# Will this change to a Trainium2 kernel pass its check?

The kernel runs 3 model parts in a row (whispe, codegen350, persimmon) on the 8 cores of one Trainium2 chip. It is written with Tile and Bass and kept as a source tree under src/, which a build step joins into one file. The check builds it, runs it in the instruction-level simulator with the race detector on, and compares the outputs with a reference. The source before the change passes.

## The change

~~~diff
--- a/src/common/softmax.py
+++ b/src/common/softmax.py
@@ -14,7 +14,7 @@
 class Pipeline:
     def __init__(self, env, pool, scores, turns, p, pt):
         self.env, self.pool = env, pool
-        self.scores, self.turns, self.p, self.pt, self.n = scores, turns, p, pt, 0
+        self.scores, self.turns, self.p, self.pt, self.n, self.due = scores, turns, p, pt, 0, []
     def score(self, u):
         nc, c = self.env.nc, self.env.consts
         u.s = self.scores.take([P, u.keys], F32)
@@ -45,7 +45,11 @@
         if self.n % 2:
             nc.scalar.copy(u.pt[:], turned[:])
         else:
-            nc.vector.tensor_copy(u.pt[:], turned[:])
+            self.due.append((u.pt, turned))
+    def copy_due(self):
+        for out, src in self.due:
+            self.env.nc.vector.tensor_copy(out[:], src[:])
+        self.due = []
     def mix(self, u):
         for rt in range(u.tiles):
             self.env.nc.tensor.matmul(u.out()[u.e, :], u.v[:, rt, u.e], u.pt[:, rt, :], start=rt == 0, stop=rt == u.tiles - 1)
@@ -58,6 +62,7 @@
                 self._warm(warm, i)
             if 0 <= i + 1 < n:
                 self.exp(units[i + 1])
+            self.copy_due()
             if 0 <= i < n:
                 self.divide(units[i])
             for u in late:
~~~

## Review

The diff defers the vector copy of turned into u.pt to a list that copy_due drains before divide. What order do score, exp, divide, the transposition and mix have in the whole of src/common/softmax.py, and which units are drained when?

~~~text
$ cat -n src/common/softmax.py | sed -n '1,80p'
1	from src.common.env import ACT, ALU, AXIS, BF16, F32, P
2	CHUNK = 512
3	def place_queries(env, layer, tokens):
4	    out = []
5	    for h in range(2):
6	        out.append(env.arena.place(f"{layer}.q{h}", [P, tokens], BF16))
7	        env.nc.gpsimd.memset(out[h][(1 - h) * P // 2 : (2 - h) * P // 2, :], 0.0)
8	    return out
9	class Unit:
10	    def __init__(self, q, k, v, head, head_dim, qt, keys, causal, out, urgent=False):
11	        self.q, self.k, self.v, self.qt, self.keys, self.causal, self.out, self.urgent = q, k, v, qt, keys, causal, out, urgent
12	        self.e = slice(head * head_dim, (head + 1) * head_dim)
13	        self.tiles = keys // P
14	class Pipeline:
15	    def __init__(self, env, pool, scores, turns, p, pt):
16	        self.env, self.pool = env, pool
17	        self.scores, self.turns, self.p, self.pt, self.n = scores, turns, p, pt, 0
18	    def score(self, u):
19	        nc, c = self.env.nc, self.env.consts
20	        u.s = self.scores.take([P, u.keys], F32)
21	        for a in range(0, u.keys, CHUNK):
22	            z = min(u.keys, a + CHUNK)
23	            last = u.causal and z == u.keys
24	            nc.tensor.matmul(u.s[:, a:z], u.q[:, u.qt * P : (u.qt + 1) * P], u.k[:, a:z], start=True, stop=not last, skip_group_check=u.causal)
25	        if u.causal:
26	            nc.tensor.matmul(u.s[:, u.keys - P :], c.ident[:], c.mask[:], start=False, stop=True, skip_group_check=True)
27	    def exp(self, u):
28	        nc = self.env.nc
29	        low, total, inv = (self.pool.tile([P, 1], F32, name=f"sm_{n}", bufs=3) for n in ("low", "sum", "inv"))
30	        nc.vector.reduce_max(low[:], u.s[:], axis=AXIS.X, negate=True)
31	        u.p = self.p.take([P, u.keys], BF16)
32	        nc.scalar.activation(u.p[:], u.s[:], ACT.Exp, bias=low[:], accum_out=total[:])
33	        u.total, u.inv = total, inv
34	    def divide(self, u):
35	        nc = self.env.nc
36	        nc.vector.reciprocal(u.inv[:], u.total[:])
37	        nc.gpsimd.tensor_scalar(u.p[:], u.p[:], u.inv[:], 1.0, op0=ALU.mult, op1=ALU.mult)
38	    def turn(self, u):
39	        nc = self.env.nc
40	        turned = self.turns.take([P, u.tiles, P], BF16)
41	        for rt in range(u.tiles):
42	            nc.tensor.transpose(turned[:, rt, :], u.p[:, rt * P : (rt + 1) * P], self.env.consts.ident[:])
43	        u.pt = self.pt.take([P, u.tiles, P], BF16)
44	        self.n += 1
45	        if self.n % 2:
46	            nc.scalar.copy(u.pt[:], turned[:])
47	        else:
48	            nc.vector.tensor_copy(u.pt[:], turned[:])
49	    def mix(self, u):
50	        for rt in range(u.tiles):
51	            self.env.nc.tensor.matmul(u.out()[u.e, :], u.v[:, rt, u.e], u.pt[:, rt, :], start=rt == 0, stop=rt == u.tiles - 1)
52	    def run(self, units, after, warm=None):
53	        n, late = len(units), []
54	        for i in range(-2, n + 2):
55	            if i + 2 < n:
56	                self.score(units[i + 2])
57	            if i < 1:
58	                self._warm(warm, i)
59	            if 0 <= i + 1 < n:
60	                self.exp(units[i + 1])
61	            if 0 <= i < n:
62	                self.divide(units[i])
63	            for u in late:
64	                after(u)
65	            late = []
66	            if 0 <= i - 1 < n:
67	                self.turn(units[i - 1])
68	            if 0 <= i - 2:
69	                self.mix(units[i - 2])
70	                late = [units[i - 2]]
71	            if late and (late[0].urgent or i == n + 1):
72	                after(late.pop())
73	            if i > 0:
74	                self._warm(warm, i)
75	            yield i
76	    def _warm(self, warm, i):
77	        self.env.consts.warm(self.env, (warm or {}).get(i, 0), self.turns.next())
~~~

The lines show unit j turned at iteration j+1 and mixed at j+2, so copy_due falls before mix; but lines 73-74 call _warm, which gets self.turns.next(), between turn and the drain. What does consts.warm write into the bank handed to it?

~~~text
$ cat -n src/common/consts.py | sed -n '1,50p'
1	from concourse.masks import make_causal_mask, make_identity
2	from src.common.env import ALU, BF16, F32, P
3	MASKED = -1e30
4	class Consts:
5	    def __init__(self, env, pool):
6	        nc, self.pool = env.nc, pool
7	        self.ident = pool.tile([P, P], BF16, name="ident")
8	        make_identity(nc, self.ident[:])
9	        self.mask = pool.tile([P, P], BF16, name="causal")
10	        make_causal_mask(nc, self.mask[:], mask_val=MASKED)
11	        self.ones = pool.tile([P, P], BF16, name="ones")
12	        nc.vector.memset(self.ones[:], 1.0)
13	        self.zeros = pool.tile([P, 512], BF16, name="zeros")
14	        nc.vector.memset(self.zeros[:], 0.0)
15	        self.spare, self.one = (pool.tile([P, 1], F32, name=n) for n in ("spare", "one"))
16	        nc.vector.memset(self.one[:], 1.0)
17	        self.minus_half = pool.tile([P, 4], F32, name="minus_half")
18	        nc.vector.memset(self.minus_half[:], -0.5)
19	    def warm(self, env, n, bank=7):
20	        ps = env.arena.bank(bank, [P, 512], F32, "warm") if n else None
21	        for _ in range(n):
22	            env.nc.tensor.matmul(ps[:], self.zeros[:, :P], self.zeros[:], start=True, stop=True)
23	    def table(self, env, func):
24	        env.nc.scalar.activation(self.spare[:], self.minus_half[:, :1], func, scale=0.0, bias=self.one[:])
25	    def probe(self, env, ap, bank=7):
26	        ps = env.arena.bank(bank, [P, ap.shape[1]], F32, "probe")
27	        return env.nc.tensor.matmul(ps[:], self.ident[:], ap, start=True, stop=True)
28	def make_pair_swap(env, pool, ident, heads, head_dim, rotated):
29	    nc = env.nc
30	    swap = pool.tile([P, P], BF16, name="pair_swap")
31	    nc.vector.memset(swap[:], 0.0)
32	    for h in range(heads):
33	        span = slice(h * head_dim, h * head_dim + rotated)
34	        src = ident[:, span].rearrange("p (j two) -> p j two", two=2)
35	        dst = swap[:, span].rearrange("p (j two) -> p j two", two=2)
36	        nc.vector.tensor_copy(dst[:, :, 1], src[:, :, 0])
37	        nc.vector.tensor_scalar(dst[:, :, 0], src[:, :, 1], -1.0, None, op0=ALU.mult)
38	    return swap
~~~

Line 77 of softmax.py passes self.turns.next() to warm, and lines 20, 31, 40 and 43 use take on scores, p, turns and pt. Where are next and take defined, and where are they called throughout src/?

~~~text
$ grep -rnE 'def next|def take|\.next\(|\.take\(|Pipeline\(|Ring\(|\.warm\(' src
src/schedule.py:28:        env.consts.warm(env, 26)
src/schedule.py:81:    env.consts.warm(env, 8, 5)
src/schedule.py:86:    env.consts.warm(env, 3, 5)
src/schedule.py:132:    env.consts.warm(env, 3, 7)
src/schedule.py:134:    env.consts.warm(env, 3, 7)
src/schedule.py:152:        finish[0].take(half)
src/schedule.py:155:    env.consts.warm(env, 3, 7)
src/schedule.py:156:    finish[1].take(0)
src/schedule.py:157:    env.consts.warm(env, 6, 7)
src/schedule.py:158:    finish[1].take(1)
src/common/arena.py:44:    def next(self):
src/common/arena.py:46:    def take(self, shape, dtype):
src/common/arena.py:47:        first = self.next()
src/common/arena.py:53:    def take(self, shape, dtype):
src/common/stream.py:9:    def take(self, n):
src/common/stream.py:37:                self._paced(s.take(depth), done)
src/common/stream.py:40:                (sem,) = s.take(1)
src/common/mlp.py:7:        ps = banks.take([P, SPAN], F32)
src/common/mlp.py:19:            ps = self.open.get(pair) or self.banks.take([P, 2, SPAN], F32)
src/common/softmax.py:20:        u.s = self.scores.take([P, u.keys], F32)
src/common/softmax.py:31:        u.p = self.p.take([P, u.keys], BF16)
src/common/softmax.py:40:        turned = self.turns.take([P, u.tiles, P], BF16)
src/common/softmax.py:43:        u.pt = self.pt.take([P, u.tiles, P], BF16)
src/common/softmax.py:77:        self.env.consts.warm(self.env, (warm or {}).get(i, 0), self.turns.next())
src/whispe/norm_in.py:27:        self.turned = [self.banks.take([P, C.KT // 2, C.SPAN], BF16) for _ in range(2)]
src/whispe/norm_in.py:29:            env.consts.warm(env, warm)
src/whispe/attention.py:7:    rings = (Ring(a, [f"w.{n}{i}" for i in range(k)]) for n, k in (("p", 4), ("pt", 3)))
src/whispe/attention.py:8:    pipe = Pipeline(env, pool, Banks(a, (0, 2), "w_s"), Banks(a, (4,), "w_t"), *rings)
src/whispe/qkv.py:12:        ps = self.banks.take([P, C.SPAN], F32)
src/whispe/qkv.py:23:        ps = self.banks.take([P, 2, P], F32)
src/persimmon/finish.py:9:def take_residual(env, st):
src/persimmon/finish.py:19:    def take(self, half):
src/codegen350/attention.py:7:    rings = (Ring(a, [f"c.{n}{i}" for i in range(2)]) for n in ("p", "pt"))
src/codegen350/attention.py:8:    pipe = Pipeline(env, pool, Banks(a, (0, 1), "c_s"), Banks(a, (2,), "c_t"), *rings)
src/codegen350/qkv.py:10:        ps = self.banks.take([P, C.SPAN], F32)
~~~

consts.py lines 19-22 show warm placing a zero matmul tile in the bank it is given, when n is nonzero; whispe/attention.py line 8 gives turns the one bank 4 and codegen350 line 8 gives it bank 2. Following next and take: where does arena.bank place a tile?

~~~text
$ cat -n src/common/arena.py | sed -n '1,65p'
1	from concourse import mybir
2	BANK, FLOAT32 = 2048, mybir.dt.float32
3	BLOCKS = range(3)
4	def _row(base, *items):
5	    out = {}
6	    for name, size in items:
7	        out[name] = (base, size)
8	        base += size
9	    return out
10	def _end(row):
11	    return max(a + n for a, n in row.values())
12	_W1 = _row(0, ("w.w_k", 2048), ("w.w_q", 2048), ("w.w_v", 2048), ("w.w_o", 16384), ("w.w_up", 8192), ("w.w_down", 8192))
13	_W2 = _row(_end(_W1), ("c.w_kqv", 6144), ("c.w_o", 2048), ("c.w_up", 8192), ("c.w_down", 8192))
14	_W3 = _row(_end(_W2), ("p.w_up", 32768), ("p.w_down", 32768))
15	_HID = _row(0, *[(f"w.hid{b}", 2048) for b in BLOCKS])
16	_P_ACT = _row(_W1["w.w_o"][0], ("p.hid", 4096), ("p.xn_own", 512), ("p.twice", 1024))
17	_IN = _row(_end(_W3), ("in.mix0", 1024), ("in.mix1", 512), *[(f"in.h{b}", 4096) for b in BLOCKS], *[(f"in.parts{b}", 4096) for b in BLOCKS], ("in.cols", 1024))
18	_FRONT = _row(_end(_IN), *[(f"w.x{t}", 2048) for t in range(6)], ("w.q0", 1536), ("w.q1", 1536), ("w.k", 1536), ("w.v", 1536), ("w.h", 12288))
19	_SOFT = _row(_end(_IN), *[(f"w.p{i}", 1536) for i in range(4)], *[(f"w.pt{i}", 1536) for i in BLOCKS])
20	_C_ACT = _row(_end(_IN), ("c.h_own", 1024), ("c.resid", 2048), ("c.q0", 1024), ("c.q1", 1024), ("c.k", 1024), ("c.v", 1024), ("c.mix", 1024), ("c.hid", 4096),
21	              *[(f"c.p{i}", 1024) for i in range(2)], *[(f"c.pt{i}", 1024) for i in range(2)], ("c.y1", 1024))
22	_TABLES = _row(_FRONT["w.h"][0], ("c.wide", 2048))
23	_PART = _row(_FRONT["w.h"][0], ("part0", 4096), ("part1", 4096), ("w.rows", 2048), ("c.rows", 2048))
24	_P_PART = _row(_PART["part0"][0], ("part00", 2048), ("part01", 2048), ("part10", 2048), ("part11", 2048))
25	_BACK = _row(_end(_FRONT), ("w.mix0", 1024), ("w.mix1", 512), ("w.x1", 3072), *[(f"w.h2_own{b}", 512) for b in BLOCKS], ("w.y0", 1536), ("w.own", 2048))
26	_P_BACK = _row(_end(_FRONT), ("p.x_flat", 1024), ("p.y2", 1024), ("p.pos0", 1024), ("p.pos1", 1024))
27	PLAN = {**_W1, **_W2, **_W3, **_HID, **_P_ACT, **_IN, **_FRONT, **_SOFT, **_C_ACT, **_TABLES, **_PART, **_P_PART, **_BACK, **_P_BACK}
28	class Arena:
29	    def __init__(self, env, stack):
30	        self.sbuf = stack.enter_context(env.tc.tile_pool(name="arena", bufs=1))
31	        self.psum = stack.enter_context(env.tc.psum_pool(name="banks", bufs=1))
32	    def place(self, name, shape, dtype):
33	        at, size = PLAN[name]
34	        n = {"bfloat16": 2, "float32": 4}[dtype.name]
35	        for d in shape[1:]:
36	            n *= d
37	        assert n <= size, (name, n, size)
38	        return self.sbuf.tile(list(shape), dtype, name=name.replace(".", "_"), offset=at)
39	    def bank(self, first, shape, dtype, name):
40	        return self.psum.tile(list(shape), dtype, name=name, tag=f"bank{first}_{name}", offset=first * BANK)
41	class Banks:
42	    def __init__(self, arena, firsts, name):
43	        self.arena, self.firsts, self.name, self.n = arena, firsts, name, 0
44	    def next(self):
45	        return self.firsts[self.n % len(self.firsts)]
46	    def take(self, shape, dtype):
47	        first = self.next()
48	        self.n += 1
49	        return self.arena.bank(first, shape, dtype, self.name)
50	class Ring:
51	    def __init__(self, arena, names):
52	        self.arena, self.names, self.n = arena, names, 0
53	    def take(self, shape, dtype):
54	        self.n += 1
55	        return self.arena.place(self.names[(self.n - 1) % len(self.names)], shape, dtype)
~~~

Following line 8 of whispe/attention.py, where a Pipeline is built with bank 4 alone for turns: which warm counts per iteration are handed to run, and how is out placed?

~~~text
$ cat -n src/whispe/attention.py | sed -n '1,60p'
1	from src.common.arena import Banks, Ring
2	from src.common.env import ALU, F32, P
3	from src.common.softmax import Pipeline, Unit
4	from src.whispe import config as C
5	def attention(env, st, pool, order):
6	    a, nc, box = env.arena, env.nc, env.exchange.inbox
7	    rings = (Ring(a, [f"w.{n}{i}" for i in range(k)]) for n, k in (("p", 4), ("pt", 3)))
8	    pipe = Pipeline(env, pool, Banks(a, (0, 2), "w_s"), Banks(a, (4,), "w_t"), *rings)
9	    units, banks, left = [], {}, [4, 2]
10	    for qt in order:
11	        for h in range(C.HEADS_HERE):
12	            units.append(Unit(st.q[h], st.k, st.v, h, C.HEAD_DIM, qt, C.TOKENS, False, lambda qt=qt: mixed(qt), h and qt in (order[3], order[-1])))
13	    def mixed(qt):
14	        if qt not in banks:
15	            banks[qt] = a.bank(6, [P, P], F32, "w_m")
16	        return banks[qt]
17	    def after(u):
18	        if u.e.start == 0:
19	            return
20	        g, b, first = u.qt // 4, u.qt // 2 % 2, u.qt % 2 * 4
21	        out, src = st.mix[g][:, first : first + 4, b * C.BLOCK : (b + 1) * C.BLOCK], mixed(u.qt)[:].rearrange("p (s i) -> p s i", s=4)
22	        nc.vector.tensor_scalar(out, src, st.cols.col("b_v"), None, op0=ALU.add)
23	        left[g] -= 1
24	        if not left[g]:
25	            env.exchange.scatter(box.mix[g][:], st.mix[g][:].rearrange("p s i -> p (s i)"))
26	    return pipe.run(units, after, {-1: 3, 0: 5, **{i: 1 for i in range(1, 13)}})
~~~

Following line 8 of codegen350/attention.py, the other place that builds a Pipeline, with bank 2 alone for turns: which warm counts does it hand to run?

~~~text
$ cat -n src/codegen350/attention.py | sed -n '1,60p'
1	from src.common.arena import Banks, Ring
2	from src.common.env import F32, P
3	from src.common.softmax import Pipeline, Unit
4	from src.codegen350 import config as C
5	def attention(env, st, pool, blocks):
6	    a, nc = env.arena, env.nc
7	    rings = (Ring(a, [f"c.{n}{i}" for i in range(2)]) for n in ("p", "pt"))
8	    pipe = Pipeline(env, pool, Banks(a, (0, 1), "c_s"), Banks(a, (2,), "c_t"), *rings)
9	    units, banks = [], {}
10	    for b in blocks:
11	        for qt in (2 * b + 1, 2 * b):
12	            for h in range(C.HEADS_HERE):
13	                units.append(Unit(st.q[h], st.k, st.v, h, C.HEAD_DIM, qt, (qt + 1) * P, True, lambda qt=qt: mixed(qt), h == 1))
14	    def mixed(qt):
15	        if qt // 2 not in banks:
16	            banks[qt // 2] = a.bank(3, [P, 2, P], F32, "c_m")
17	        return banks[qt // 2][:, qt % 2, :]
18	    def after(u):
19	        if u.e.start:
20	            nc.vector.tensor_copy(st.mix[:, u.qt * P : (u.qt + 1) * P], u.out())
21	    return pipe.run(units, after, {-1: 2, 0: 2})
~~~

The lines show next does not advance, so warm places a tile at bank 4 (arena.py 44-45, 40), and whispe line 26 asks one warm matmul for iterations 1 to 12; unit 1 (n=2) is turned at 2 and drained at 3. Codegen350 has counts at -1 and 0 alone. What does the Tile library do when a tile is accessed after an overlapping one with an explicit offset was placed?

~~~text
$ grep -rnE 'overlap|released|overwritten|stale|offset=|def release|evict' docs
(library or docs, not printed)
~~~

Which file and lines of the library source decide what an explicit offset in a pool does with older tiles that share its bytes, and how later accesses to them are treated?

~~~text
$ grep -rnE '[Oo]verlap.*(tile|pool)|(tile|pool).*overlap|released|TileRelease|stale|[Dd]eadlock|after.*release' lib/concourse
(library or docs, not printed)
~~~

The library grep pointed to the deadlock report of lib/concourse/tile_scheduler.py from line 95 and did not decide it; the docs grep pointed to docs/trainium-docs/programming-models/02-tile.md, lines 29, 36 and 48. What does that page say of an older tile read after an overlapping tile was written, and of slots reused?

~~~text
$ cat -n docs/trainium-docs/programming-models/02-tile.md | sed -n '20,80p'
(library or docs, not printed)
~~~

In whispe the warm tile lies on bank 4 between the deferred reads. Which places in src/ call attention, set the order of query tiles, and interleave other work or place tiles by bank?

~~~text
$ grep -rnE 'attention\(|order|HEADS_HERE =|\.bank\(|Banks\(|manual_schedule|TileContext' src
src/schedule.py:8:from src.common.order import chain, drain, play, weave
src/schedule.py:27:    with env.tc.manual_schedule():
src/schedule.py:31:        whispe_attention(env, const, pool, w, c, p, att)
src/schedule.py:67:    att = w_attention.attention(env, w, pool, (2, 3, 0, 1, 4, 5))
src/schedule.py:72:def whispe_attention(env, const, pool, w, c, p, att):
src/schedule.py:119:    weave(c_attention.attention(env, c, pool, (1,)), down[1].mlp())
src/schedule.py:120:    drain(down[1].attention())
src/schedule.py:122:    queries, att = project.queries(0), c_attention.attention(env, c, pool, (0,))
src/schedule.py:143:    drain(down.mlp(), down.attention())
src/common/arena.py:49:        return self.arena.bank(first, shape, dtype, self.name)
src/common/hot.py:5:        self.banks = [env.arena.bank(b, [P, 512], F32, f"hot_{name}") for b in banks]
src/common/consts.py:20:        ps = env.arena.bank(bank, [P, 512], F32, "warm") if n else None
src/common/consts.py:26:        ps = env.arena.bank(bank, [P, ap.shape[1]], F32, "probe")
src/whispe/config.py:4:HEADS_HERE = 2
src/whispe/norm_in.py:9:        self.banks = Banks(env.arena, range(4), "turn")
src/whispe/mlp.py:9:    return hidden(env, Banks(env.arena, banks, "w_up"), st.w_up, lambda kt: env.exchange.inbox.h[b][:, :, kt, :], C.HT, gelu)
src/whispe/mlp.py:18:    yield from Partial(env, Banks(env.arena, banks, "w_dn"), part, C.KT, ("dve", "act")).add(terms, True, True)
src/whispe/mlp.py:22:    ps = env.arena.bank(bank, [P, C.KT, C.BLOCK], F32, "w_sum")
src/whispe/mlp.py:27:    ps = env.arena.bank(bank, [C.OWN, C.DIM], BF16, "w_rows")
src/whispe/setup.py:46:    ps = env.arena.bank(7, [P, C.HT], F32, "fold")
src/whispe/setup.py:57:    st.cols = turn_rows(env, const, env.arena.bank(7, [P, 128], BF16, "cols"), st.rows, st.spans, "w")
src/whispe/merge.py:8:    y = env.arena.bank(7, [P, C.KT, last - first], F32, "w_y")
src/whispe/merge.py:20:    sums = env.arena.bank(5, [P, 2, last - first], F32, "w_ln")
src/whispe/attention.py:5:def attention(env, st, pool, order):
src/whispe/attention.py:8:    pipe = Pipeline(env, pool, Banks(a, (0, 2), "w_s"), Banks(a, (4,), "w_t"), *rings)
src/whispe/attention.py:10:    for qt in order:
src/whispe/attention.py:12:            units.append(Unit(st.q[h], st.k, st.v, h, C.HEAD_DIM, qt, C.TOKENS, False, lambda qt=qt: mixed(qt), h and qt in (order[3], order[-1])))
src/whispe/attention.py:15:            banks[qt] = a.bank(6, [P, P], F32, "w_m")
src/whispe/qkv.py:7:        self.banks = Banks(env.arena, (4, 5, 6, 7), "qkv")
src/persimmon/norm_in.py:5:    sums = env.arena.bank(bank, [P, 2, C.BLOCK], F32, "p_ln")
src/persimmon/setup.py:20:    st.cols = turn_rows(env, const, env.arena.bank(3, [P, 128], BF16, "cols"), st.rows, st.spans, "p")
src/persimmon/setup.py:22:    ps = env.arena.bank(3, [P, C.HT], F32, "fold")
src/persimmon/finish.py:14:        self.ps = env.arena.bank(bank, [P, C.COLS], F32, "p_sum")
src/build.py:179:    order, begun = [], set()
src/build.py:185:            if x not in begun and (x in m.strong or not any(needs(x, y, set()) for y in begun - set(order))):
src/build.py:187:        order.append(name)
src/build.py:193:    for name in order:
src/build.py:202:    print(f"{target.name}: {len(order)} modules, {len(out)} lines")
src/codegen350/config.py:4:HEADS_HERE = 2
src/codegen350/norm_in.py:6:    sums = env.arena.bank(bank, [P, 2, C.BLOCK], F32, "c_ln")
(54 lines in all)
~~~

The page 02-tile.md says that the first write of a tile waits for the last use of tiles written earlier on its bytes, and schedule.py line 27 opens manual_schedule. The warm matmul after unit 1 must then wait for a later vector copy. What runs between the yields of both pipelines?

~~~text
$ cat -n src/schedule.py | sed -n '62,132p'
62	    project.values(1)
63	    norm.turn(2, 2)
64	    warm(env, 3)
65	    norm.affine(2)
66	    project.turned("k", 2)
67	    att = w_attention.attention(env, w, pool, (2, 3, 0, 1, 4, 5))
68	    play(att)
69	    project.values(2)
70	    project.turned("q", 2)
71	    return att
72	def whispe_attention(env, const, pool, w, c, p, att):
73	    fold = w_setup.fold(env, w, const)
74	    play((att, 3))
75	    for _ in range(5):
76	        play(att, fold)
77	    play((att, 4))
78	    c_setup.widen(env, c)
79	    merge = w_merge.merge(env, w, pool, 0)
80	    play(merge, (att, 2), (fold, 3))
81	    env.consts.warm(env, 8, 5)
82	    drain(fold, merge, att)
83	    c_setup.turn(env, c, const)
84	    p_setup.turn(env, p, const)
85	    env.consts.table(env, ACT.Gelu_apprx_tanh)
86	    env.consts.warm(env, 3, 5)
87	def whispe_mlp(env, const, pool, w, c, p):
88	    p_setup.load(env, p, "w_up", env.consts.probe(env, env.exchange.inbox.h[1][:, 0, 0, :]))
89	    w_mlp.up_hot(env, w, 1)
90	    fold = c_setup.fold(env, c, const)
91	    for _ in w_mlp.up(env, w, 0):
92	        play((fold, 3))
93	    merge = w_merge.merge(env, w, pool, 1)
94	    play(merge)
95	    for b in (1, 0):
96	        for _ in w_mlp.down(env, w, b, part(env, 1 - b)):
97	            play((fold, 2), merge)
98	    drain(merge, fold)
99	    c_setup.place(env, c)
100	    up, p_fold = w_mlp.up(env, w, 2), p_setup.fold(env, p, const)
101	    play((p_fold, 2), (up, 4))
102	    w_mlp.finish(env, w, 1, 6)
103	    norm = {b: c_norm.norm_in(env, c, pool, w.y0, b, (4, 7)[b]) for b in (1, 0)}
104	    play((p_fold, 1), norm[1], (p_fold, 2), norm[1], p_fold)
105	    drain(norm[1])
106	    w_mlp.finish(env, w, 0, 5)
107	    play(norm[0], p_fold, norm[0], p_fold)
108	    drain(norm[0], p_fold, w_mlp.down(env, w, 2, part(env, 0)))
109	def codegen(env, const, pool, w, c, p):
110	    project = c_qkv.Project(env, c, pool)
111	    drain(project.run(1))
112	    c_mlp.up_hot(env, c, 1)
113	    env.consts.table(env, ACT.Exp)
114	    keys = project.run(0, False)
115	    play(keys)
116	    p_setup.load(env, p, "w_down", project.last)
117	    drain(keys, p_setup.scale(env, p))
118	    down = [c_mlp.Down(env, c, b, part(env, b)) for b in (0, 1)]
119	    weave(c_attention.attention(env, c, pool, (1,)), down[1].mlp())
120	    drain(down[1].attention())
121	    add = p_setup.add(env, p)
122	    queries, att = project.queries(0), c_attention.attention(env, c, pool, (0,))
123	    play(queries, add)
124	    drain(queries)
125	    play((att, 3), add, att, add)
126	    drain(att)
127	    c_mlp.finish(env, c, 1, 2)
128	    p_setup.place(env, p)
129	    y1 = c.y1[:, :, 32:64]
130	    norm = p_norm.norm_in(env, p, pool, y1, 3)
131	    play(norm)
132	    env.consts.warm(env, 3, 7)
~~~

Lines 75-76 advance att and then fold five times, after line 74 ran att to iteration 1; so fold stands between the warm of iteration 2 and the deferred copy of iteration 3. Following w_setup.fold and its bank 7 tile: does a step of fold hold PE matmuls and then a DVE instruction that reads them?

~~~text
$ cat -n src/whispe/setup.py | sed -n '36,75p'
36	    st.k = a.place("w.k", [P, C.TOKENS], BF16)
37	    st.q = place_queries(env, "w", C.TOKENS)
38	    st.v = a.place("w.v", [P, C.TT, P], BF16)
39	    st.mix = [a.place(f"w.mix{g}", [P, RANKS, b - a0], BF16) for g, (a0, b) in enumerate(C.GROUPS)]
40	    st.x1 = a.place("w.x1", [P, C.KT, C.OWN], F32)
41	    st.h2_own = [a.place(f"w.h2_own{b}", [P, C.KT, C.BLOCK], BF16) for b in blocks]
42	    st.y0 = a.place("w.y0", [P, C.KT, C.OWN], BF16)
43	def place_hidden(env, st):
44	    st.hid = [env.arena.place(f"w.hid{b}", [P, C.HT, C.SPAN], BF16) for b in range(C.BLOCKS)]
45	def fold(env, st, const):
46	    ps = env.arena.bank(7, [P, C.HT], F32, "fold")
47	    yield from fold_bias(env, ps, st.w_up, st.cols.exact("b_m"))
48	    st.b_up = const.tile([P, C.HT], F32, name="w_b_up")
49	    env.nc.vector.tensor_tensor(st.b_up[:], ps[:], st.cols.col("b_up"), op=ALU.add)
50	    yield
51	    yield from fold_gain(env, st.w_up, st.cols.col("g_m"))
52	def turn_gains(env, st, const):
53	    st.gain, st.bias = (const.tile([P, C.KT], F32, name=f"w_{n}_a32") for n in ("g", "b"))
54	    env.nc.vector.tensor_copy(st.gain[:], st.g_a[:])
55	    env.nc.vector.tensor_copy(st.bias[:], st.b_a[:])
56	def turn(env, st, const):
57	    st.cols = turn_rows(env, const, env.arena.bank(7, [P, 128], BF16, "cols"), st.rows, st.spans, "w")
58	    st.b_q = const.tile([P, 1], F32, name="w_b_q")
59	    env.nc.vector.tensor_scalar(st.b_q[:], st.cols.col("b_q"), C.SCALE, None, op0=ALU.mult)
~~~

The fold lines show a bank 7 tile and a DVE add at line 49 that reads it, though the steps inside fold_bias were not shown, so which step holds PE matmuls and add together stays open. The forecast weighs whether PE, held at a warm tile in bank 4, can block vector instructions standing ahead of the deferred copy.

## Verdict

1. The change moves every second PSUM copy from turn at iteration i to copy_due at i+1, ahead of mix (softmax.py 60-70). Order inside the pipeline stays copy, then mix; the last copy precedes the last mix.
2. Before, turned was copied before _warm (lines 73-77). Now _warm comes between transpose and the deferred copy. Banks.next does not advance (arena.py 44-45), turns owns bank 4 alone, and whispe/attention.py 26 gives one warm matmul at iterations 1 to 12. The warm tile lies on turned's bytes.
3. The Tile page says a first write waits for the last use of the earlier tile. So the PE warm waits for the DVE copy emitted later; a race or bad read is therefore unlikely.
4. Inside the pipeline, DVE has only reduce_max of unit i+2 between them, whose score precedes that warm on PE: no cycle there.
5. Other generators stand between. schedule.py 75-76 puts fold after iterations 2 to 6; lines 80-82 put fold, merge and more PE warms between iterations 12 and 13, while unit 11, turned at 12 with n=12, is undrained. DVE work there that reads PE results queued behind the warm stands ahead of the copy: PE waits for DVE, DVE for PE. The engines of merge, the fold steps and the order in drain were not read, so this is likely, not shown.
6. Codegen350 warms only at -1 and 0, before any turn; what weave adds on bank 2 stays open. The heaviest risk is the cycle: deadlock.

Forecast: deadlock.

## The check

~~~text
tile_stack_whispe_codegen350_persimmon.py: 33 modules, 1282 lines
E   concourse.bass_interp.DeadlockException: Deadlock detected!
E   Tile warm_997 (needed by I-998, InstMatmult from src/common/consts.py:22) is waiting for a slot of tag 'bank4_warm' of pool 'banks' (bufs=1); live tiles on the bytes of that tag's free slots: w_t_982.
E   If tiles on the same bytes must be live at the same time, give one of them other bytes, for example with offset= or a larger ring window.
Core 0 deadlocked waiting for tile slot warm_997 (space=PSUM, bytes=262144, tag=Some("bank4_warm_banks_105")) in I-998
(cores stuck: [0]; every core's waits and its program are in check.log)
1 failed
~~~

## Finding the cause

The verdict named the cycle, and the message confirms warm_997 held by w_t_982 on bank 4. The fold steps, merge and what stands ahead on DVE were left open. Which instructions does check.log show waiting?

~~~text
$ grep -rnE 'warm_997|w_t_982|I-99[0-9]|I-98[0-9]|I-100[0-9]|DVE|Vector' check.log
2:Core 0, ins I-1003, InstMatmult from src/common/consts.py:22 deadlocked waiting for instruction I-998, InstMatmult from src/common/consts.py:22 to start in instruction I-1003
3:Core 0, ins I-1004, InstMatmult from src/common/consts.py:22 deadlocked waiting for instruction I-1003, InstMatmult from src/common/consts.py:22 to start in instruction I-1004
4:Core 0, ins I-1005, InstMatmult from src/common/consts.py:22 deadlocked waiting for instruction I-1004, InstMatmult from src/common/consts.py:22 to start in instruction I-1005
5:Core 0, ins I-1006, InstMatmult from src/common/consts.py:22 deadlocked waiting for instruction I-1005, InstMatmult from src/common/consts.py:22 to start in instruction I-1006
6:Core 0, ins I-1007, InstMatmult from src/common/consts.py:22 deadlocked waiting for instruction I-1006, InstMatmult from src/common/consts.py:22 to start in instruction I-1007
7:Core 0, ins I-1008, InstMatmult from src/common/consts.py:22 deadlocked waiting for instruction I-1007, InstMatmult from src/common/consts.py:22 to start in instruction I-1008
8:Core 0, ins I-1009, InstMatmult from src/common/consts.py:22 deadlocked waiting for instruction I-1008, InstMatmult from src/common/consts.py:22 to start in instruction I-1009
9:Core 0, ins I-1010, InstMatmult from src/common/consts.py:22 deadlocked waiting for instruction I-1009, InstMatmult from src/common/consts.py:22 to start in instruction I-1010
310:Core 0, ins I-1085, InstMatmult from src/common/norms.py:23 deadlocked waiting for instruction I-1003, InstMatmult from src/common/consts.py:22 to start in instruction I-1085
453:Core 0, ins I-1163, InstMatmult from src/common/consts.py:22 deadlocked waiting for instruction I-1003, InstMatmult from src/common/consts.py:22 to start in instruction I-1163
455:Core 0, ins I-1164, InstMatmult from src/common/consts.py:22 deadlocked waiting for instruction I-1003, InstMatmult from src/common/consts.py:22 to start in instruction I-1164
458:Core 0, ins I-1165, InstMatmult from src/common/consts.py:22 deadlocked waiting for instruction I-1003, InstMatmult from src/common/consts.py:22 to start in instruction I-1165
1749:Core 0, ins I-1465, InstMatmult from src/common/mlp.py:25 deadlocked waiting for instruction I-998, InstMatmult from src/common/consts.py:22 to start in instruction I-1465
7056:Core 0, ins I-4022, BassTilePoolBoundary (release boundary of pool const) from src/main.py:14 deadlocked waiting for instruction I-998, InstMatmult from src/common/consts.py:22 to complete in instruction I-4022
7119:Core 0, ins I-4022, BassTilePoolBoundary (release boundary of pool const) from src/main.py:14 deadlocked waiting for instruction I-1004, InstMatmult from src/common/consts.py:22 to complete in instruction I-4022
7147:Core 0, ins I-4022, BassTilePoolBoundary (release boundary of pool const) from src/main.py:14 deadlocked waiting for instruction I-1006, InstMatmult from src/common/consts.py:22 to complete in instruction I-4022
[cut]
~~~

Merge stands between iterations at schedule.py line 80 and places bank 5 at merge.py line 20, as the listing of bank calls showed. In which step does it place bank 5, and which engines does it use, so that bank 5 can be weighed as another home for the warm tile?

~~~text
$ cat -n src/whispe/merge.py | sed -n '1,60p'
1	from src.common.env import ACT, ALU, BF16, F32, P
2	from src.common.norms import norm_columns
3	from src.whispe import config as C
4	def merge(env, st, pool, g):
5	    nc, box = env.nc, env.exchange.inbox
6	    first, last = C.GROUPS[g]
7	    own = slice(first, last)
8	    y = env.arena.bank(7, [P, C.KT, last - first], F32, "w_y")
9	    for ct in range(C.KT):
10	        nc.tensor.matmul(y[:, ct, :], st.own[:, ct * P : (ct + 1) * P], env.consts.ident[: C.OWN, own], start=ct == 0, stop=False, skip_group_check=True)
11	    for ct in range(C.KT):
12	        env.bias.onto_features("w.b_o", y[:, ct, :], ct, False)
13	    yield
14	    for ct in range(C.KT):
15	        for r in range(C.KT):
16	            nc.tensor.matmul(y[:, ct, :], st.w_o[:, r, ct * P : (ct + 1) * P], box.mix[g][:, r, :], start=False, stop=r == C.KT - 1, skip_group_check=True)
17	    near = pool.tile([P, C.KT, last - first], BF16, name="x1_near", bufs=1)
18	    nc.vector.tensor_copy(near[:], y[:])
19	    nc.scalar.copy(st.x1[:, :, own], y[:])
20	    sums = env.arena.bank(5, [P, 2, last - first], F32, "w_ln")
21	    blocks = {f - first: f // C.BLOCK for f in range(first, last, C.BLOCK)}
22	    outs = {f: st.h2_own[b][:] for f, b in reversed(blocks.items())}
23	    def sent(f):
24	        b = blocks[f]
25	        env.exchange.gather(box.h[b][:].rearrange("p r k i -> p r (k i)"), st.h2_own[b][:].rearrange("p k i -> p (k i)"))
26	    bias = st.cols.col("b_down").unsqueeze(2).broadcast_to([P, C.KT, last - first])
27	    yield from norm_columns(env, pool, sums, outs, st.x1[:, :, own], near[:], C.EPS, sent, ACT.Gelu_apprx_tanh if g else ACT.Exp)
28	    nc.gpsimd.tensor_tensor(st.x1[:, :, own], st.x1[:, :, own], bias, op=ALU.add)
~~~

Fold calls fold_bias and fold_gain, whose steps were left open, and play, drain and weave decide what runs between iterations. Where are these functions defined in src/?

~~~text
$ grep -rnE 'def (fold_bias|fold_gain|play|drain|weave|turn_rows|chain)' src
src/common/order.py:1:def play(*line):
src/common/order.py:9:def drain(*stages):
src/common/order.py:13:def chain(*stages):
src/common/order.py:23:def weave(main, *others, every=1, first=0):
src/common/vectors.py:21:def turn_rows(env, pool, bank, rows, spans, name):
src/common/fold.py:2:def fold_bias(env, ps, w, bias):
src/common/fold.py:8:def fold_gain(env, w, gain, engine="dve"):
~~~

Codegen350 pipelines defer copies on bank 2 too, and weave runs that of block 1 with down[1].mlp(); that was left open. Following c_mlp.Down at schedule.py line 118: which banks and engines does it use?

~~~text
$ cat -n src/codegen350/mlp.py | sed -n '1,60p'
1	from src.common.arena import Banks
2	from src.common.env import ACT, ALU, BF16, F32, P, RANKS
3	from src.common.hot import Hot, hidden_jobs
4	from src.common.mlp import Partial, hidden, total
5	from src.codegen350 import config as C
6	def _cols(b):
7	    return slice(b * C.SPAN, (b + 1) * C.SPAN)
8	def up(env, st, b):
9	    def gelu(t, ps):
10	        env.nc.scalar.activation(st.hid[:, t, _cols(b)], ps, ACT.Gelu_apprx_tanh, bias=st.bias[:, 3 + t : 4 + t])
11	    return hidden(env, Banks(env.arena, (0, 1), "c_up"), st.w_up, lambda kt: env.exchange.inbox.h[b][:, :, kt, :], C.HT, gelu)
12	def up_hot(env, st, b):
13	    def gelu(t, engine, ps):
14	        return engine.activation(st.hid[:, t, _cols(b)], ps, ACT.Gelu_apprx_tanh, bias=st.bias[:, 3 + t : 4 + t])
15	    src = env.exchange.inbox.h[b]
16	    jobs = hidden_jobs(st.w_up, lambda kt: src[:, :, kt, :], C.HT, gelu)
17	    Hot(env, f"c_up{b}", (0, 1), (env.nc.scalar,)).run(jobs, [st.w_up, src], [st.hid, st.bias])
18	class Down:
19	    def __init__(self, env, st, b, part):
20	        self.env, self.st, self.b, self.part = env, st, b, part
21	        self.sum = Partial(env, Banks(env.arena, (4, 5, 6, 7), "c_dn"), part, C.KT, ("dve", "act"))
22	    def mlp(self):
23	        st = self.st
24	        return self.sum.add([(st.w_down[:, ht, :], st.hid[:, ht, _cols(self.b)]) for ht in range(C.HT)], True, False)
25	    def attention(self):
26	        st, x = self.st, self.env.exchange
27	        yield from self.sum.add([(st.w_o[:, 0, :], st.mix[:, _cols(self.b)])], False, True)
28	        x.scatter(x.inbox.parts[self.b][:], self.part[:].rearrange("p s f -> p (s f)"))
29	def finish(env, st, b, bank):
30	    ps = env.arena.bank(bank, [P, C.KT, C.BLOCK], F32, "c_sum")
31	    total(env, ps[:], env.exchange.inbox.parts[b][:].rearrange("p r (k i) -> p r k i", i=C.BLOCK), env.consts.ident)
32	    env.nc.vector.tensor_tensor(st.y1[:, :, b * C.BLOCK : (b + 1) * C.BLOCK], ps[:], st.resid[:, b, :, :], op=ALU.add)
33	def rows_out(env, st, bank):
34	    nc, y1 = env.nc, env.exchange.inbox.y1
35	    ps = env.arena.bank(bank, [C.OWN, C.DIM], BF16, "c_rows")
36	    for kt in range(C.KT):
37	        nc.tensor.transpose(ps[:, kt * P : (kt + 1) * P], st.y1[:, kt, :], env.consts.ident[:])
38	    rows = env.arena.place("c.rows", [C.OWN, C.DIM], BF16)
39	    nc.scalar.copy(rows[:], ps[:])
40	    by_core = y1[:, :].rearrange("(b r i) n -> r b i n", r=RANKS, i=C.BLOCK)
41	    env.exchange.to_zero(y1[:, :], lambda r: by_core[r], rows[:], lambda: nc.sync.dma_start(env.outs[1][:, :], y1[:, :]))
~~~

merge.py places bank 5 at line 20, after its first yield; Down uses banks 4 to 7, so no codegen350 tile of the interleaved Down lies on bank 2. I-998 precedes the eight warms of schedule.py line 81, hence belongs to iteration 12. Where are the qkv tiles, the earlier users of bank 5, last read?

~~~text
$ cat -n src/whispe/qkv.py | sed -n '1,50p'
1	from src.common.arena import Banks
2	from src.common.env import ACT, F32, P
3	from src.whispe import config as C
4	class Project:
5	    def __init__(self, env, st):
6	        self.env, self.st = env, st
7	        self.banks = Banks(env.arena, (4, 5, 6, 7), "qkv")
8	    def turned(self, name, third):
9	        env, st = self.env, self.st
10	        w = getattr(st, "w_" + name)
11	        cols = slice(third * C.SPAN, (third + 1) * C.SPAN)
12	        ps = self.banks.take([P, C.SPAN], F32)
13	        for kt in range(C.KT):
14	            env.nc.tensor.matmul(ps[:], w[:, kt, :], st.h[:, kt, cols], start=kt == 0, stop=kt == C.KT - 1)
15	        if name == "k":
16	            env.nc.scalar.activation(st.k[:, cols], ps[:], ACT.Identity, bias=st.cols.col("b_k"))
17	            return
18	        for h in range(C.HEADS_HERE):
19	            e = slice(h * C.HEAD_DIM, (h + 1) * C.HEAD_DIM)
20	            env.nc.scalar.activation(st.q[h][e, cols], ps[e, :], ACT.Identity, bias=st.b_q[e, :], scale=C.SCALE)
21	    def values(self, third):
22	        env, st = self.env, self.st
23	        ps = self.banks.take([P, 2, P], F32)
24	        for j in range(2):
25	            tt = 2 * third + j
26	            for kt in range(C.KT):
27	                env.nc.tensor.matmul(ps[:, j, :], st.h[:, kt, tt * P : (tt + 1) * P], st.w_v[:, kt, :], start=kt == 0, stop=kt == C.KT - 1)
28	        env.nc.vector.tensor_copy(st.v[:, 2 * third : 2 * third + 2, :], ps[:])
~~~

check.log line 310 names I-1085 from norms.py line 23 as behind I-1003, a warm. Which DVE instructions follow that matmul in norm_columns, so that they stand ahead of the copy of iteration 13?

~~~text
$ cat -n src/common/norms.py | sed -n '1,60p'
1	from src.common.env import ACT, ALU, BF16, F32, P
2	CHUNK = 512
3	def row_moments(env, pool, mv, x):
4	    nc = env.nc
5	    rows, cols = x.shape
6	    n = cols // CHUNK
7	    stats = pool.tile([rows, n, nc.vector.BN_STATS_DIM], F32, name="ln_stats")
8	    for c in range(n):
9	        nc.vector.bn_stats(stats[:, c, :], x[:, c * CHUNK : (c + 1) * CHUNK])
10	    nc.vector.bn_aggr(mv, stats[:])
11	def affine_columns(env, out, turned, gain, bias, engine):
12	    if engine == "act":
13	        env.nc.scalar.activation(out, turned, ACT.Identity, bias=bias, scale=gain)
14	    else:
15	        env.nc.vector.tensor_scalar(out, turned, gain, bias, op0=ALU.mult, op1=ALU.add)
16	def norm_columns(env, pool, sums, outs, x, x_bf16, eps, sent, then=ACT.Gelu_apprx_tanh):
17	    nc = env.nc
18	    _, tiles, n = x.shape
19	    dim = tiles * P
20	    wide = [P, tiles, n]
21	    env.consts.table(env, ACT.Sqrt)
22	    for t in range(tiles):
23	        nc.tensor.matmul(sums[:, 0, :], env.consts.ones[:], x_bf16[:, t, :], start=t == 0, stop=t == tiles - 1)
24	    yield
25	    c = pool.tile(wide, F32, name="lc_c", bufs=1)
26	    nc.vector.scalar_tensor_tensor(c[:], sums[:, 0, :].unsqueeze(1).broadcast_to(wide), -1.0 / dim, x, op0=ALU.mult, op1=ALU.add)
27	    sq = pool.tile(wide, BF16, name="lc_sq", bufs=1)
28	    nc.vector.tensor_tensor(sq[:], c[:], c[:], op=ALU.mult)
29	    for t in range(tiles):
30	        nc.tensor.matmul(sums[:, 1, :], env.consts.ones[:], sq[:, t, :], start=t == 0, stop=t == tiles - 1)
31	    yield
32	    std, scale = (pool.tile([P, n], F32, name=f"lc_{k}", bufs=1) for k in ("std", "scale"))
33	    nc.scalar.activation(std[:], sums[:, 1, :], ACT.Sqrt, bias=eps_tile(env, pool, eps), scale=1.0 / dim)
34	    env.consts.table(env, then)
35	    nc.vector.reciprocal(scale[:], std[:])
36	    for first, out in outs.items():
37	        part = slice(first, first + out.shape[2])
38	        nc.vector.tensor_tensor(out, c[:, :, part], scale[:, part].unsqueeze(1).broadcast_to(list(out.shape)), op=ALU.mult)
39	        sent(first)
40	def eps_tile(env, pool, eps):
41	    if not hasattr(env.consts, "eps"):
42	        env.consts.eps = {}
43	    if eps not in env.consts.eps:
44	        tile = env.consts.pool.tile([P, 1], F32, name="eps")
45	        env.nc.gpsimd.memset(tile[:], eps)
46	        env.consts.eps[eps] = tile
47	    return env.consts.eps[eps][:]
~~~

drain(fold, merge, att) at schedule.py line 82 decides whether merge is exhausted before iteration 13, which was left open. What do drain and play in src/common/order.py do with their arguments?

~~~text
$ cat -n src/common/order.py | sed -n '1,40p'
1	def play(*line):
2	    for item in line:
3	        stage, n = item if isinstance(item, tuple) else (item, 1)
4	        for _ in range(n):
5	            if hasattr(stage, "__next__"):
6	                next(stage, None)
7	            else:
8	                stage()
9	def drain(*stages):
10	    for stage in stages:
11	        for _ in stage:
12	            pass
13	def chain(*stages):
14	    for stage in stages:
15	        if hasattr(stage, "__next__"):
16	            yield from stage
17	        else:
18	            made = stage()
19	            if hasattr(made, "__next__"):
20	                yield from made
21	            else:
22	                yield
23	def weave(main, *others, every=1, first=0):
24	    rest = chain(*others)
25	    for n, _ in enumerate(main):
26	        if n >= first and (n - first) % every == every - 1:
27	            next(rest, None)
28	    drain(rest)
~~~

Fold is advanced after iterations 2 to 6 and thrice after 12, and its steps were left open. Which engines and which tiles do fold_bias and fold_gain use between their yields?

~~~text
$ cat -n src/common/fold.py | sed -n '1,30p'
1	from src.common.env import ALU, P
2	def fold_bias(env, ps, w, bias):
3	    k_tiles = w.shape[1]
4	    for t in range(w.shape[2] // P):
5	        for kt in range(k_tiles):
6	            env.nc.tensor.matmul(ps[:, t : t + 1], w[:, kt, t * P : (t + 1) * P], bias[:, kt : kt + 1], start=kt == 0, stop=kt == k_tiles - 1)
7	        yield
8	def fold_gain(env, w, gain, engine="dve"):
9	    for kt in range(w.shape[1]):
10	        if engine == "pool":
11	            env.nc.gpsimd.tensor_scalar(w[:, kt, :], w[:, kt, :], gain[:, kt : kt + 1], 1.0, op0=ALU.mult, op1=ALU.mult)
12	        else:
13	            env.nc.vector.tensor_scalar(w[:, kt, :], w[:, kt, :], gain[:, kt : kt + 1], None, op0=ALU.mult)
14	        yield
15	def scale_high(env, w, gain):
16	    half = w.shape[1] // 2
17	    for kt in range(half, 2 * half):
18	        env.nc.gpsimd.tensor_scalar(w[:, kt, :], w[:, kt, :], gain[:, kt : kt + 1], 1.0, op0=ALU.mult, op1=ALU.mult)
19	        yield
20	def add_high(env, w, gain):
21	    half = w.shape[1] // 2
22	    for kt in range(half):
23	        env.nc.vector.scalar_tensor_tensor(w[:, kt, :], w[:, kt, :], gain[:, kt : kt + 1], w[:, kt + half, :], op0=ALU.mult, op1=ALU.add)
24	        yield
~~~

The bank after that of turns is 5 in whispe and 3 in codegen350, where attention.py line 16 places c_m. Following the qkv listing: do codegen350 projections leave a reader of bank 3 for later than the warms at -1 and 0?

~~~text
$ cat -n src/codegen350/qkv.py | sed -n '1,50p'
1	from src.common.arena import Banks
2	from src.common.env import ACT, ALU, BF16, F32, P
3	from src.codegen350 import config as C
4	class Project:
5	    def __init__(self, env, st, pool):
6	        self.env, self.st, self.pool = env, st, pool
7	        self.banks = Banks(env.arena, (0, 1), "c_qkv")
8	    def flat(self, n, b):
9	        nc, st = self.env.nc, self.st
10	        ps = self.banks.take([P, C.SPAN], F32)
11	        for kt in range(C.KT):
12	            self.last = nc.tensor.matmul(ps[:], st.w_kqv[:, kt, n * P : (n + 1) * P], self.env.exchange.inbox.h[b][:, :, kt, :], start=kt == 0, stop=kt == C.KT - 1)
13	        flat = self.pool.tile([P, C.SPAN], BF16, name="flat", bufs=3)
14	        nc.scalar.activation(flat[:], ps[:], ACT.Identity, bias=st.bias[:, n : n + 1], scale=C.SCALE if n == 1 else 1.0)
15	        return flat
16	    def rotate(self, name, flat, b):
17	        nc, st = self.env.nc, self.st
18	        cols = slice(b * C.SPAN, (b + 1) * C.SPAN)
19	        swapped = self.env.arena.bank(2, [P, C.SPAN], F32, "c_rot")
20	        nc.tensor.matmul(swapped[:], st.swap[:], flat[:], start=True, stop=True)
21	        part = self.pool.tile([P, C.SPAN], BF16, name="part")
22	        nc.vector.tensor_tensor(flat[:], flat[:], st.cos[:, cols], op=ALU.mult)
23	        nc.vector.tensor_tensor(part[:], swapped[:], st.sin[:, cols], op=ALU.mult)
24	        if name == "k":
25	            nc.vector.tensor_tensor(st.k[:, cols], flat[:], part[:], op=ALU.add)
26	            return
27	        for h in range(C.HEADS_HERE):
28	            e = slice(h * C.HEAD_DIM, (h + 1) * C.HEAD_DIM)
29	            nc.vector.tensor_tensor(st.q[h][e, cols], flat[e, :], part[e, :], op=ALU.add)
30	    def turn_values(self, flat, b):
31	        nc, st = self.env.nc, self.st
32	        turned = self.env.arena.bank(3, [P, 2, P], BF16, "c_v")
33	        for j in range(2):
34	            nc.tensor.transpose(turned[:, j, :], flat[:, j * P : (j + 1) * P], self.env.consts.ident[:])
35	        nc.vector.tensor_copy(st.v[:, 2 * b : 2 * b + 2, :], turned[:])
36	    def run(self, b, queries=True):
37	        k = self.flat(0, b)
38	        yield
39	        v = self.flat(2, b)
40	        self.rotate("k", k, b)
41	        yield
42	        if queries:
43	            q = self.flat(1, b)
44	            yield
45	        self.turn_values(v, b)
46	        if queries:
47	            self.rotate("q", q, b)
48	    def queries(self, b):
49	        q = self.flat(1, b)
50	        yield
~~~

The lines show bank 3 read in the step that fills it (qkv.py 32-35), so no later reader remains from it; mixed tiles come after the warms at -1 and 0 of their own pipeline. Does the build accept the deferred copies with warm on the bank after that of turns?

The message names warm_997 on bank 4, which waits for w_t_982. I-998 precedes the eight warms of schedule.py line 81, so it is likely the warm of iteration 12 in whispe, and w_t_982 the turned tile of unit 11 (n=12, even, deferred). Its vector copy is emitted at iteration 13. drain at schedule.py line 82 exhausts fold and merge first. The vector instruction at norms.py line 26 therefore stands ahead of that copy and reads sums from the matmuls of line 23, which stand on PE behind warm_997 (check.log line 310). PE waits for DVE and DVE for PE. The self.due.append of the change opened this gap, because softmax.py hands warm the bank of turns, which still holds the uncopied tile.

~~~diff
--- a/src/common/softmax.py
+++ b/src/common/softmax.py
@@ -79,5 +79,5 @@
                 self._warm(warm, i)
             yield i
     def _warm(self, warm, i):
-        self.env.consts.warm(self.env, (warm or {}).get(i, 0), self.turns.next())
+        self.env.consts.warm(self.env, (warm or {}).get(i, 0), self.turns.next() + 1)
 
~~~

The check likely passes. The whispe warms move to bank 5, where merge places its sums after iteration 12, and the codegen350 warms to bank 3, ahead of the mixed tiles of their own pipeline. No warm then waits for an uncopied turned tile, and the deferred copies stay.

~~~text
tile_stack_whispe_codegen350_persimmon.py: 33 modules, 1282 lines
Relative error of output 0 in the simulator: 3.471e-03
Relative error of output 1 in the simulator: 5.095e-03
Relative error of output 2 in the simulator: 5.961e-03
1 passed
~~~

## Why

In src/common/softmax.py the change delays every second copy of turned to copy_due, one iteration later, while _warm still placed its tile on the bank of turned. The build deadlocked with warm_997 waiting for w_t_982 on bank 4. That fits iteration 12 of whispe: src/schedule.py line 82 drains merge before iteration 13 emits the copy, and DVE instructions ahead of it, at src/whispe/merge.py line 18 and src/common/norms.py line 26, read matmuls standing on PE behind the warm. Moving the warms one bank on, with the copies delayed, passed. This bears out the shared bank; no run isolates which DVE instruction closed the cycle. In these runs, a warm on turned's bank deadlocked with merge's work emitted between it and the copy; the copy emitted before the warm held, as did the warm on the next bank.

Read before the verdict: src/common/softmax.py:1-80, src/common/consts.py:1-50, src/common/arena.py:1-65, src/whispe/attention.py:1-60, src/codegen350/attention.py:1-60, docs/trainium-docs/programming-models/02-tile.md:20-80, src/schedule.py:62-132, src/whispe/setup.py:36-75.
